# Will this change to a Trainium2 kernel pass its check?

The kernel runs 3 model parts in a row (tinystar, lstm, stablelm) on the 8 cores of one Trainium2 chip. It is written with Tile and Bass and kept as a source tree under src/, which a build step joins into one file. The check builds it, runs it in the instruction-level simulator with the race detector on, and compares the outputs with a reference. The source before the change passes.

## The change

~~~diff
--- a/src/common/consts.py
+++ b/src/common/consts.py
@@ -2,7 +2,7 @@
 from src.common.order import Section
 from src.common.types import BF16, F32, P, Act, Alu
 class Consts:
-    def __init__(self, lanes, arena, first):
+    def __init__(self, lanes, arena, first, rows):
         nc = lanes.nc
         region = arena.region("const")
         self.ident = region.take("ident", [P, P], BF16)
@@ -24,10 +24,12 @@
             n = s.dve.mark(nc.vector.memset(self.minus_half[:], -0.5))
             s.act.wait(s.dve, n)
             self.table(s, Act.Exp)
+            for t in rows:
+                s.dve.mark(nc.vector.memset(t[:], 0.0))
             s.dve.wait(s.pool, made)
             s.dve.mark(nc.vector.tensor_copy(self.ident[:], ident32[:]))
             s.done(s.pool, count, ident32)
-            s.done(s.dve, self.ident, self.ones, self.minus_half, ident32)
+            s.done(s.dve, self.ident, self.ones, self.minus_half, ident32, *rows)
     def load_core(self, s):
         return s.load(self.loaded, self.core[:], self.count[:, bass.ds(self.pid, 1)], self.core, self.count)
     def table(self, s, function):
--- a/src/duet.py
+++ b/src/duet.py
@@ -65,13 +65,13 @@
         return (
             (self.second_drive, self.pump(3), self.drive(1, low), self.turn(4)),
             (self.drive(1, high), self.own_inputs, self.columns, self.pump(3), self.drive(2, low), self.turn(2), self.decode.prepare),
-            (self.product(0), self.drive(2, (2,)), self.first_rows, self.pump(2), self.drive(2, (3,)), self.turned_rows(0), self.turn(4)),
+            (self.product(0), self.drive(2, (2,)), self.first_rows, self.drive(2, (3,)), self.turned_rows(0), self.turn(4)),
             (self.pump(3), self.drive(3, low + high), self.turn(2)),
-            (self.own_columns, self.pump(3), self.qkv(0), self.qkv(1), self.rotate),
+            (self.own_columns, self.pump(4), self.qkv(0), self.qkv(1), self.rotate),
             (self.pump(3), self.queries, self.product(1), self.scores(0), self.turned_rows(1), self.rows(0)),
-            (self.pump(3), self.product(2), self.scores(1), self.scores(2), self.rows(1), self.weigh(0), self.weigh(1), self.rows(2), self.spread(0), self.spread(1)),
+            (self.pump(4), self.product(2), self.scores(1), self.scores(2), self.rows(1), self.weigh(0), self.weigh(1), self.rows(2), self.spread(0), self.spread(1)),
             (self.pump(4), self.scores(3), self.rows(3), self.weigh(2), self.weigh(3), self.qkv(2), self.mixed(0), self.mixed(1), self.spread(2),
-             self.taken(0), self.spread(3), self.finished(0), self.mixed(2), self.mixed(3)),
+             self.taken(0), self.finished(0), self.spread(3), self.mixed(2), self.mixed(3)),
         )
     def sends(self):
         ls, sl, gather = self.ls, self.sl, self.exchange.gather
@@ -95,18 +95,18 @@
             else:
                 steps.run(lanes, arena, c, ls, n, self.exchange, pieces, sends)
         with Section(lanes, "mix") as s:
+            self.product(3)(s)
             self.taken(1)(s)
             self.finished(1)(s)
             self.turned_rows(2)(s)
         for half in range(2):
             self.exchange.gather(sl.mixall[half][:].rearrange("p r u b -> p r (u b)"), sl.mixt[half][:].rearrange("p u b -> p (u b)"))
-        output.run(lanes, arena, sl, 0)
         with Section(lanes, "rows") as s:
-            self.product(3)(s)
             self.turned_rows(3)(s)
             s.sp.wait(s.act, s.act.n)
         self.exchange.to_first(*(outputs.rows(ls, i) for i in range(2, 4)))
-        output.run(lanes, arena, sl, 1)
+        for half in range(2):
+            output.run(lanes, arena, sl, half)
         outputs.store_tokens()
         for i in range(1, 4):
             outputs.store_rows(i)
--- a/src/schedule.py
+++ b/src/schedule.py
@@ -41,13 +41,13 @@
     stream = Stream(lanes)
     def first(s, c):
         tinystar_load.first(s, ins, c, ts, lanes.dma())
-    c = Consts(lanes, arena, first)
+    c = Consts(lanes, arena, first, (*ts.rows, ls.b_in, sl.bias))
     outputs = Outputs(nc, outs, c.pid)
     stream.add(all_loads(ins, c, ts, ls, sl))
     keys, vectors = Keys(sl), [lanes.dma() for _ in range(2)]
     buffers = [*(t[:] for t in (*ts.kvall, *ts.htx, ts.partx, *ls.xt, *ls.state, sl.x, *sl.mixall, *sl.y2all)), *outputs.buffers()]
     with Exchange(tc, SENDS, buffers) as exchange:
         hand_over = lambda s, ready: lstm_start.turned(s, arena, c, ls, ready)
-        tinystar.run(lanes, arena, c, ts, stream, exchange, ins, vectors, (ls.b_in, sl.bias), ls.y0, hand_over, keys)
+        tinystar.run(lanes, arena, c, ts, stream, exchange, ins, vectors, ls.y0, hand_over, keys)
         Duet(lanes, arena, c, ls, sl, keys, stream, exchange, ins, vectors[0]).run(outputs)
 
--- a/src/tinystar/layers.py
+++ b/src/tinystar/layers.py
@@ -1,7 +1,7 @@
 from src.tinystar import attend, ffn, project, start
 from src.tinystar.config import E, LAYERS
-def run(lanes, arena, c, p, stream, exchange, ins, vectors, rows, y, tail, keys):
-    gap = start.run(lanes, arena, c, p, stream, ins, *vectors, (*p.rows, *rows))
+def run(lanes, arena, c, p, stream, exchange, ins, vectors, y, tail, keys):
+    gap = start.run(lanes, arena, c, p, stream, ins, *vectors)
     for l in range(LAYERS):
         project.run(lanes, arena, c, p, l)
         exchange.gather(p.kvall[l][:], p.kv[:])
--- a/src/tinystar/start.py
+++ b/src/tinystar/start.py
@@ -26,12 +26,10 @@
     s.done(s.dve, gap, p.mask, c.core)
     s.done(s.act, p.maskt, arena.pairs[3])
     s.done(s.pe, arena.pairs[3])
-def run(lanes, arena, c, p, stream, ins, vectors, others, rows):
+def run(lanes, arena, c, p, stream, ins, vectors, others):
     nc = lanes.nc
     gap = arena.region("act", skip=36 * 1024).take("gap", [P, 2 * P], F32)
     gaps(nc, gap)
-    for t in rows:
-        nc.gpsimd.memset(t[:], 0.0)
     with Section(lanes, "start") as s:
         load.first_vectors(s, ins, p, 0, vectors, nc.scalar)
         stream.pump(s, 2)
~~~

## Review

The change moves memsets of the row tiles from gpsimd in start.py to the vector engine in consts.py, reorders duet.py steps and alters pump counts. common/order.py holds the Section class that consts.py imports. How do Section, mark, wait and done count and order engine work?

~~~text
$ cat -n src/common/order.py | sed -n '1,76p'
1	class Lane:
2	    def __init__(self, engine, sem):
3	        self.engine, self.sem, self.n, self.seen = engine, sem, 0, {}
4	    def mark(self, inst, by=1):
5	        inst.then_inc(self.sem, by)
6	        self.n += by
7	        return self.n
8	    def wait(self, other, n):
9	        if n > self.seen.get(other, 0):
10	            self.engine.wait_ge(other.sem, n)
11	            self.seen[other] = n
12	    def wait_self(self):
13	        self.wait(self, self.n)
14	class Lanes:
15	    def __init__(self, tc, dmas):
16	        nc = tc.nc
17	        self.tc, self.nc = tc, nc
18	        self.spare = [tc.alloc_semaphore(f"dma{i}") for i in range(dmas)]
19	        self.pe = Lane(nc.tensor, tc.alloc_semaphore("lane_pe"))
20	        self.act = Lane(nc.scalar, tc.alloc_semaphore("lane_act"))
21	        self.dve = Lane(nc.vector, tc.alloc_semaphore("lane_dve"))
22	        self.pool = Lane(nc.gpsimd, tc.alloc_semaphore("lane_pool"))
23	        self.sp = Lane(nc.sync, None)
24	        self.dmas = []
25	    def dma(self):
26	        lane = Lane(None, self.spare.pop(0))
27	        self.dmas.append(lane)
28	        return lane
29	class Section:
30	    def __init__(self, lanes, name):
31	        self.lanes, self.name, self.keys, self.credits, self.arrivals = lanes, name, {}, {}, {}
32	        self.ends, self.hands, self.banks = {}, [], {}
33	        self.pe, self.act, self.dve, self.pool, self.sp = lanes.pe, lanes.act, lanes.dve, lanes.pool, lanes.sp
34	    def _all(self):
35	        return [self.pe, self.act, self.dve, self.pool, self.sp, *self.lanes.dmas]
36	    def __enter__(self):
37	        for lane in self._all():
38	            lane.n, lane.seen = 0, {}
39	        self.guard = self.lanes.tc.tile_critical(name=self.name, done=self.keys)
40	        self.guard.__enter__()
41	        return self
42	    def done(self, lane, *tensors):
43	        self.banks.update({(lane, t.name): (lane.n, t) for t in tensors if t.name.startswith("banks")})
44	        self.ends.setdefault(lane, {}).update((t.name, t) for t in tensors if not t.name.startswith("banks"))
45	    def hand(self, lane, *tensors, skip=0):
46	        self.hands.append((lane, lane.n + skip, tensors))
47	    def alone(self, c, lane, *tensors):
48	        self.hand(lane, *tensors)
49	        lane.mark(lane.engine.copy(c.spark[:], c.minus_half[:]) if lane is self.act else lane.engine.engine_nop())
50	    def early(self, lane, *tensors):
51	        lane.engine.clobber_nop([lane.engine.lower_ap(t[:]) for t in tensors])
52	    def give(self, what, lane, n=None):
53	        self.credits.setdefault(what, []).append((lane, lane.n if n is None else n))
54	    def claim(self, lane, *what):
55	        for one in what:
56	            for other, n in self.credits.pop(one, ()):
57	                lane.wait(other, n)
58	    def arrived(self, lane, tensor):
59	        for dma, n in self.arrivals.get(tensor.name, ()):
60	            lane.wait(dma, n)
61	    def load(self, lane, out, in_, *tensors, engine=None, run=None):
62	        cap = {"max_dma_last_dim": run} if run else {}
63	        n = lane.mark((engine or self.lanes.nc.sync).dma_start(out=out, in_=in_, **cap), 16)
64	        if tensors:
65	            self.done(lane, *tensors)
66	        return n
67	    def __exit__(self, *args):
68	        if args[0] is None:
69	            for (lane, _), (n, bank) in self.banks.items():
70	                self.keys.setdefault((lane.sem, n), []).append(bank[:])
71	            for lane, n, tensors in self.hands:
72	                self.keys.setdefault((lane.sem, min(n, lane.n)), []).extend(t[:] for t in tensors)
73	            for lane in self._all():
74	                if lane.n:
75	                    self.keys.setdefault((lane.sem, lane.n), []).extend(t[:] for t in self.ends.get(lane, {}).values())
76	        return self.guard.__exit__(*args)
~~~

order.py lines 36 to 41 showed that each Section resets lane counts and opens a tile_critical; lines 67 to 75 fill its keys, with banks and the tensors of hand at the counts noted for them and the other tensors of done at the final counts. In src/duet.py the change swaps finished(0) and spread(3), moves product(3) and output.run for half 0, and shifts pump counts. In what order do the products, takes and finishes of Duet's pieces run before the change?

~~~text
$ cat -n src/duet.py | sed -n '1,80p'
1	from src.common import norm
2	from src.common.order import Section
3	from src.common.types import Act
4	from src.common.warm import warm
5	from src.lstm import cell, project, start, steps
6	from src.stablelm import attend, heads, load, output
7	class Duet:
8	    def __init__(self, lanes, arena, c, ls, sl, keys, stream, exchange, ins, vectors):
9	        self.lanes, self.arena, self.c, self.ls, self.sl, self.stream, self.exchange = lanes, arena, c, ls, sl, stream, exchange
10	        self.keys, self.decode = keys, attend.Decode(lanes.nc, arena, c, sl)
11	        self.own, self.vectors, self.ins = lanes.dma(), vectors, ins
12	    def turn(self, n):
13	        return lambda s: self.keys.turn(s, n)
14	    def pump(self, n):
15	        return lambda s: self.stream.pump(s, n)
16	    def drive(self, i, quarters, step=(0, 1)):
17	        return lambda s: cell.drive(s, self.arena, self.c, self.ls, i, quarters, step)
18	    def second_drive(self, s):
19	        self.drive(0, range(4), (1,))(s)
20	    def columns(self, s):
21	        load.columns(s, self.arena, self.c, self.sl, 4)
22	    def warm(self, n):
23	        def piece(s):
24	            warm(s, self.arena, 5, self.c.ident[:], self.ls.w_back[:, 0, :], n)
25	            s.done(s.pe, self.c.ident)
26	        return piece
27	    def own_inputs(self, s):
28	        project.own_columns(s, self.c, self.ls, s.dve)
29	    def product(self, i):
30	        return lambda s: project.product(s, self.arena, self.c, self.ls, i, 7)
31	    def turned_rows(self, i):
32	        return lambda s: project.turned(s, self.arena, self.c, self.ls, i, 7)
33	    def first_rows(self, s):
34	        project.first_rows(s, self.arena, self.c, self.ls, 6)
35	    def statistics(self, s):
36	        heads.statistics(s, self.sl)
37	    def own_columns(self, s):
38	        load.own_input(s, self.c, self.sl, self.own)
39	    def qkv(self, part):
40	        return lambda s: heads.project(s, self.arena, self.c, self.sl, part)
41	    def rotate(self, s):
42	        heads.rotate(s, self.sl)
43	    def queries(self, s):
44	        heads.spread(s, self.arena, self.c, self.sl, self.decode)
45	    def scores(self, g):
46	        return lambda s: self.decode.scores(s, g)
47	    def rows(self, *groups):
48	        return lambda s: self.decode.rows(s, *groups)
49	    def weigh(self, g):
50	        return lambda s: self.decode.weigh(s, g)
51	    def spread(self, g):
52	        return lambda s: self.decode.spread(s, g)
53	    def mixed(self, g):
54	        return lambda s: self.decode.mix(s, g)
55	    def taken(self, half):
56	        def piece(s):
57	            self.decode.take(s, 2 * half)
58	            self.decode.take(s, 2 * half + 1)
59	            self.decode.new_weights(s, half)
60	        return piece
61	    def finished(self, half):
62	        return lambda s: self.decode.finish(s, half)
63	    def pieces(self):
64	        low, high = (0, 1), (2, 3)
65	        return (
66	            (self.second_drive, self.pump(3), self.drive(1, low), self.turn(4)),
67	            (self.drive(1, high), self.own_inputs, self.columns, self.pump(3), self.drive(2, low), self.turn(2), self.decode.prepare),
68	            (self.product(0), self.drive(2, (2,)), self.first_rows, self.pump(2), self.drive(2, (3,)), self.turned_rows(0), self.turn(4)),
69	            (self.pump(3), self.drive(3, low + high), self.turn(2)),
70	            (self.own_columns, self.pump(3), self.qkv(0), self.qkv(1), self.rotate),
71	            (self.pump(3), self.queries, self.product(1), self.scores(0), self.turned_rows(1), self.rows(0)),
72	            (self.pump(3), self.product(2), self.scores(1), self.scores(2), self.rows(1), self.weigh(0), self.weigh(1), self.rows(2), self.spread(0), self.spread(1)),
73	            (self.pump(4), self.scores(3), self.rows(3), self.weigh(2), self.weigh(3), self.qkv(2), self.mixed(0), self.mixed(1), self.spread(2),
74	             self.taken(0), self.spread(3), self.finished(0), self.mixed(2), self.mixed(3)),
75	        )
76	    def sends(self):
77	        ls, sl, gather = self.ls, self.sl, self.exchange.gather
78	        rows = lambda i: lambda: self.exchange.to_first(self.outputs.rows(ls, i))
79	        tokens, store = lambda: self.outputs.tokens(self.exchange, ls), self.outputs
80	        return ((), (), (lambda: gather(sl.x[:], ls.first[:]),), (), (rows(0),), (), (rows(1), lambda: store.store_rows(0)), (tokens,))
~~~

duet.py lines 64 to 75 give the pieces: spread(3) stands before finished(0) on line 74, which the change swaps. What do lines 81 to 116 do with product(3), output.run and the sends?

~~~text
$ cat -n src/duet.py | sed -n '81,116p'
81	    def run(self, outputs):
82	        self.outputs = outputs
83	        lanes, arena, c, ls, sl = self.lanes, self.arena, self.c, self.ls, self.sl
84	        start.send_inputs(ls, self.exchange)
85	        with Section(lanes, "start_state") as s:
86	            start.start_state(s, arena, c, ls)
87	            c.table(s, Act.Exp)
88	            load.small(s, self.ins, sl, self.vectors)
89	            self.keys.turn(s, 6)
90	        for n, (pieces, sends) in enumerate(zip(self.pieces(), self.sends())):
91	            if n == 3:
92	                steps.run(lanes, arena, c, ls, n, self.exchange, pieces, sends, (self.statistics,), lambda: norm.power(lanes, c, sl))
93	                with Section(lanes, "centre") as s:
94	                    heads.turned(s, arena, c, sl)
95	            else:
96	                steps.run(lanes, arena, c, ls, n, self.exchange, pieces, sends)
97	        with Section(lanes, "mix") as s:
98	            self.taken(1)(s)
99	            self.finished(1)(s)
100	            self.turned_rows(2)(s)
101	        for half in range(2):
102	            self.exchange.gather(sl.mixall[half][:].rearrange("p r u b -> p r (u b)"), sl.mixt[half][:].rearrange("p u b -> p (u b)"))
103	        output.run(lanes, arena, sl, 0)
104	        with Section(lanes, "rows") as s:
105	            self.product(3)(s)
106	            self.turned_rows(3)(s)
107	            s.sp.wait(s.act, s.act.n)
108	        self.exchange.to_first(*(outputs.rows(ls, i) for i in range(2, 4)))
109	        output.run(lanes, arena, sl, 1)
110	        outputs.store_tokens()
111	        for i in range(1, 4):
112	            outputs.store_rows(i)
113	        self.exchange.to_first(*((sl.y2all[half][rows], sl.y2[half][rows], lambda r, half=half, rows=rows: sl.y2all[half][rows, r, :])
114	                                 for half, rows in enumerate((slice(0, 64), slice(64, 128)))))
115	        for half in range(2):
116	            outputs.store_last(sl.y2all[half], half)
~~~

duet.py lines 97 to 109 put product(3) after output.run(0) and before turned_rows(3); the change runs product(3) ahead of turned_rows(2), and both take bank 7. Do product and turned of lstm/project.py share a tile or bank whose product(2) result is still unread?

~~~text
$ cat -n src/lstm/project.py | sed -n '1,43p'
1	import concourse.bass as bass
2	from src.common import moves
3	from src.common.types import P, Act
4	from src.lstm.config import AHEAD, FT, KT, PER, SEQS
5	def own_columns(s, c, p, lane):
6	    for i, n in enumerate(AHEAD):
7	        src = p.xt[i][:].rearrange("p r (n f b) -> p n f r b", f=FT, b=PER)[:, :, bass.ds(c.pid % FT, 1)]
8	        out = p.xown[:, i:i + n, :].rearrange("p n (f r b) -> p n f r b", f=1, r=8)
9	        lane.mark((s.lanes.nc.scalar.copy if lane is s.act else s.lanes.nc.vector.tensor_copy)(out, src))
10	    s.done(lane, p.xown, *p.xt)
11	def product(s, arena, c, p, i, bank):
12	    nc = s.lanes.nc
13	    ps = arena.bank(bank)[:, 0:2 * SEQS]
14	    s.claim(s.pe, bank)
15	    for k in range(KT):
16	        nc.tensor.matmul(ps, lhsT=p.w_own[:, k, :], rhs=p.state[i][:, :, k, :], start=k == 0, stop=False)
17	    last = nc.tensor.matmul(ps, lhsT=c.ident[:], rhs=p.xown[:, 2 * i:2 * i + 2, :], start=False, stop=True)
18	    s.act.wait(s.pe, s.pe.mark(last))
19	    s.claim(s.act, "yt read")
20	    for t in range(2):
21	        out, src = p.yt[:, t, :].rearrange("p (b r) -> p r b", r=8), ps[:, t * SEQS:(t + 1) * SEQS].rearrange("p (r b) -> p r b", r=8)
22	        last = nc.scalar.activation(out, src, Act.Identity, bias=p.b_own[:, 0:1])
23	    n = s.act.mark(last)
24	    s.give(bank, s.act)
25	    s.give("yt", s.act, n)
26	    s.done(s.pe, p.w_own, p.state[i], p.xown, c.ident, arena.pairs[bank // 2])
27	    s.done(s.act, p.yt, p.b_own, arena.pairs[bank // 2])
28	def turned(s, arena, c, p, i, bank):
29	    ps = arena.bank16(bank)[0:SEQS, 0:2 * P]
30	    s.claim(s.pe, bank, "yt")
31	    n = moves.turn(s, c, ps, [p.yt[:, t, :] for t in range(2)])
32	    s.give("yt read", s.pe, n)
33	    s.give(bank, s.act, moves.copy_after(s, s.act, p.y1[i][:].rearrange("p t u -> p (t u)"), ps, (s.pe, n)))
34	    s.done(s.pe, p.yt, c.ident, arena.pairs[bank // 2])
35	    s.hand(s.act, p.y1[i])
36	    s.done(s.act, arena.pairs[bank // 2])
37	def first_rows(s, arena, c, p, bank):
38	    ps = arena.bank16(bank)[:, 0:P]
39	    s.claim(s.pe, bank, "yt")
40	    n = moves.turn(s, c, ps, [p.yt[:].rearrange("p t b -> p (t b)")[:, 0:P]])
41	    s.give(bank, s.dve, moves.copy_after(s, s.dve, p.first[:], ps, (s.pe, n)))
42	    s.done(s.pe, p.yt)
43	    s.hand(s.dve, p.first)
~~~

product (project.py lines 11 to 27) writes yt and turned (28 to 36) reads it, so product(3) ahead of turned_rows(2) overwrites product(2). Still open is spread(3) against finished(0): duet.py line 74 places taken(0), spread(3), finished(0), mixed(2) in one Section, and the change runs finished(0) before spread(3). Which tiles does spread use in stablelm/attend.py up to line 75, and which waits order them?

~~~text
$ cat -n src/stablelm/attend.py | sed -n '1,75p'
1	from src.common import moves
2	from src.common.types import P, Act, Alu, Axis
3	from src.stablelm.config import CHUNK, E, HEADS, OWN, PARTS, PER, SCALE
4	from src.stablelm.heads import regroup
5	SCORES = MIX = (4, 5, 0, 1)
6	class Decode:
7	    def __init__(self, nc, arena, c, p):
8	        self.nc, self.arena, self.c, self.p = nc, arena, c, p
9	        self.counts = {}
10	    def note(self, s, lane, *key):
11	        self.counts.setdefault((s, *key), []).append((lane, lane.n))
12	    def follow(self, s, lane, *key):
13	        for other, n in self.counts.get((s, *key), ()):
14	            lane.wait(other, n)
15	    def prepare(self, s):
16	        for t in (self.p.qx, *self.p.px):
17	            s.dve.mark(self.nc.vector.memset(t[:], 0.0))
18	        s.done(s.dve, self.p.qx, *self.p.px)
19	    def scores(self, s, g):
20	        nc, p, bank = self.nc, self.p, SCORES[g]
21	        s.claim(s.pe, bank)
22	        ps = self.arena.bank(bank)[:, 0:P].rearrange("p (h b) -> p h b", b=PER)
23	        for keys in p.keys[PARTS * g:PARTS * (g + 1)]:
24	            s.claim(s.pe, ("turned", keys.name))
25	        self.follow(s, s.pe, "queries")
26	        for b in range(g * PER, (g + 1) * PER):
27	            keys = p.keys[b // CHUNK]
28	            for t in range(2):
29	                last = nc.tensor.matmul(ps[:, :, b % PER], lhsT=keys[:, b % CHUNK, :, t], rhs=p.qx[:, t, :, b], start=b % PER + t == 0,
30	                                        stop=b % PER + t == PER, skip_group_check=True)
31	        s.pe.mark(last)
32	        self.note(s, s.pe, "scored", g)
33	        for keys in p.keys[PARTS * g:PARTS * (g + 1)]:
34	            s.give(keys.name, s.pe)
35	        s.done(s.pe, p.qx, self.arena.pairs[bank // 2], *p.keys[PARTS * g:PARTS * (g + 1)])
36	    def turned_scores(self, g):
37	        return self.arena.bank(SCORES[g])[:, P:2 * P]
38	    def rows(self, s, *groups):
39	        p, counts = self.p, []
40	        for g in groups:
41	            self.follow(s, s.act, "scored", g)
42	            counts.append(moves.copy(s, s.act, p.scores[:, g, :], self.arena.bank(SCORES[g])[:, 0:P]))
43	            s.done(s.act, p.scores, self.arena.pairs[SCORES[g] // 2])
44	        for g, n in zip(groups, counts):
45	            s.pe.wait(s.act, n)
46	            s.pe.mark(self.nc.tensor.transpose(self.turned_scores(g), p.scores[:, g, :], self.c.ident32[:]))
47	            self.note(s, s.pe, "rows", g)
48	            s.done(s.pe, p.scores, self.arena.pairs[SCORES[g] // 2], self.c.ident32)
49	    def weigh(self, s, g):
50	        nc, p, pair = self.nc, self.p, self.arena.pairs[SCORES[g] // 2]
51	        col = lambda i: p.stat[:, i, g:g + 1]
52	        self.follow(s, s.dve, "rows", g)
53	        s.dve.mark(nc.vector.reduce_max(col(1), self.turned_scores(g), axis=Axis.X))
54	        s.dve.wait_self()
55	        n = s.dve.mark(nc.vector.tensor_scalar(col(1), col(1), col(0), -SCALE, Alu.max, Alu.mult))
56	        s.act.wait(s.dve, n)
57	        s.act.mark(nc.scalar.activation(p.weights[:, g, :], self.turned_scores(g), Act.Exp, bias=col(1), scale=SCALE, accum_out=col(3)))
58	        s.act.mark(nc.scalar.activation(col(2), col(0), Act.Exp, bias=col(1), scale=SCALE))
59	        s.give(SCORES[g], s.act)
60	        self.note(s, s.act, "weighed", g)
61	        s.done(s.dve, p.stat, pair)
62	        s.done(s.act, p.stat, p.weights, pair)
63	    def spread(self, s, g):
64	        nc, p = self.nc, self.p
65	        col = lambda i: p.stat[:, i, g:g + 1]
66	        self.follow(s, s.dve, "weighed", g)
67	        s.dve.mark(nc.vector.tensor_tensor(col(4), col(3), col(2), Alu.add))
68	        s.dve.wait_self()
69	        s.dve.mark(nc.vector.reciprocal(col(4), col(4)))
70	        s.dve.wait_self()
71	        s.dve.mark(nc.vector.tensor_scalar(p.weights[:, g, :], p.weights[:, g, :], col(4), None, Alu.mult))
72	        s.dve.mark(nc.vector.tensor_tensor(col(5), col(2), col(4), Alu.mult))
73	        s.dve.wait_self()
74	        s.dve.mark(nc.vector.transpose(p.back[:, g, :], p.weights[:, g, :]))
75	        s.dve.wait_self()
~~~

The rest of spread, and take, finish and mix, stand in the second half of the file. What do lines 76 to 141 of stablelm/attend.py write, and on which banks?

~~~text
$ cat -n src/stablelm/attend.py | sed -n '76,141p'
76	        src = p.back[:, g, :].rearrange("p (r s b) -> p r s b", r=2, s=2)
77	        out = p.px[g][:].rearrange("p r (h s) b -> p h r s b", s=2)
78	        s.act.wait(s.dve, s.dve.n)
79	        for h in range(HEADS):
80	            rows = slice(h * PER, (h + 1) * PER)
81	            moves.copy(s, s.dve if h < 2 else s.act, out[rows, h], src[rows])
82	        for lane in (s.act, s.dve):
83	            self.note(s, lane, "spread", g)
84	            s.done(lane, p.stat, p.weights, p.back, p.px[g])
85	    def mix(self, s, g):
86	        nc, p, bank = self.nc, self.p, MIX[g]
87	        s.claim(s.pe, bank)
88	        self.follow(s, s.pe, "spread", g)
89	        ps = self.arena.bank(bank)[:, 0:8 * PER]
90	        for b in range(g * PER, (g + 1) * PER):
91	            values, at = p.values[b // CHUNK], b % PER * 8
92	            s.arrived(s.pe, values)
93	            for pair in range(2):
94	                last = nc.tensor.matmul(ps[:, at:at + 8], lhsT=values[:, b % CHUNK, pair * P:(pair + 1) * P], rhs=p.px[g][:, pair, :, b % PER],
95	                                        start=at == 0 and pair == 0, stop=b % PER == PER - 1 and pair == 1, skip_group_check=True)
96	        s.pe.mark(last)
97	        self.note(s, s.pe, "mixed", g)
98	        s.done(s.pe, p.px[g], self.arena.pairs[bank // 2], *p.values[PARTS * g:PARTS * (g + 1)])
99	    def take(self, s, g):
100	        p, pair = self.p, self.arena.pairs[MIX[g] // 2]
101	        src = self.arena.bank(MIX[g])[:, 0:8 * PER].rearrange("p (b h s) -> p s h b", h=HEADS, s=2)
102	        for t, lane in enumerate((s.act, s.dve)):
103	            rows = slice(t * E, (t + 1) * E)
104	            self.follow(s, lane, "mixed", g)
105	            moves.copy(s, lane, p.m1[rows, :, g * PER:(g + 1) * PER], src[rows, t])
106	            self.note(s, lane, "taken", g)
107	            s.give(MIX[g], lane)
108	            s.done(lane, p.m1, pair)
109	    def new_weights(self, s, half):
110	        rows = slice(half * 64, half * 64 + 64)
111	        for g in (2 * half, 2 * half + 1):
112	            self.follow(s, s.dve, "spread", g)
113	        s.dve.wait_self()
114	        s.claim(s.pe, 6)
115	        s.give(6, s.dve, regroup(s, self.p, self.arena.bank(6), self.p.stat[:, 5, :], self.p.stat[:, 6, :], half, rows))
116	    def finish(self, s, half):
117	        nc, p = self.nc, self.p
118	        rows = slice(half * 64, half * 64 + 64)
119	        for g in (2 * half, 2 * half + 1):
120	            self.follow(s, s.pe, "taken", g)
121	        s.claim(s.pe, 2 + half)
122	        ps = self.arena.bank(2 + half)[rows, 0:OWN]
123	        for h in range(HEADS):
124	            last = nc.tensor.matmul(ps[:, h * E:(h + 1) * E], lhsT=p.m1[:, h, rows], rhs=p.stack[:], start=h == 0, stop=h == 3, skip_group_check=True)
125	        n = s.pe.mark(last)
126	        heads = lambda t: t.rearrange("p (h e) -> p h e", e=E)
127	        new = heads(p.qkv[rows, 2 * OWN:])
128	        s.claim(s.dve, "qkv")
129	        s.dve.wait_self()
130	        s.dve.mark(nc.vector.tensor_tensor(heads(p.mix32[rows, :]), new, p.stat[rows, 6, :].unsqueeze(2).to_broadcast([64, HEADS, E]), Alu.mult))
131	        s.dve.wait_self()
132	        s.dve.wait(s.pe, n)
133	        n = s.dve.mark(nc.vector.tensor_tensor(p.mixb[rows, :], p.mix32[rows, :], ps, Alu.add))
134	        s.claim(s.pe, 7)
135	        s.pe.wait(s.dve, n)
136	        out = self.arena.bank16(7)[:, 0:P]
137	        n = moves.turn(s, self.c, out, [p.mixb[rows, u * P:(u + 1) * P] for u in range(2)], rows)
138	        s.give(7, s.dve, moves.copy_after(s, s.dve, p.mixt[half][:].rearrange("p u b -> p (u b)"), out, (s.pe, n)))
139	        s.done(s.pe, p.m1, p.stack, p.mixb, self.c.ident, self.arena.pairs[1], self.arena.pairs[3])
140	        s.alone(self.c, s.dve, p.mixt[half])
141	        s.done(s.dve, p.mix32, p.mixb, p.stat, p.qkv, self.arena.pairs[1], self.arena.pairs[3])
~~~

Each piece of Duet goes to steps.run with its sends. How does lstm/steps.py nest the pieces and sends with its own work?

~~~text
$ cat -n src/lstm/steps.py | sed -n '1,32p'
1	from src.common.order import Section
2	from src.common.warm import warm
3	from src.lstm import cell
4	def run(lanes, arena, c, p, n, exchange, pieces, after, ahead=(), power=None):
5	    i, t = divmod(n, 2)
6	    with Section(lanes, f"step{n}") as s:
7	        s.early(s.pe, arena.pairs[i % 2])
8	        if n == 0:
9	            state = p.h0t
10	            cell.back(s, arena, p, 0, 0, state)
11	            warm(s, arena, 4, c.ident[:], p.w_back[:, 0, :], 8)
12	            s.done(s.pe, c.ident)
13	            cell.drive(s, arena, c, p, 0, (0, 1, 2), (0,))
14	            most = s.pe.n
15	            cell.drive(s, arena, c, p, 0, (3,), (0,))
16	            ready = s.pe.n
17	            s.done(s.pe, state)
18	        else:
19	            state = p.state[(n - 1) // 2]
20	            most, ready = cell.back(s, arena, p, i, t, state[:, (n - 1) % 2])
21	            s.hand(s.pe, state)
22	        for piece in ahead:
23	            piece(s)
24	        cell.advance(s, arena, p, i, t, most, ready)
25	        s.sp.wait(s.dve, s.dve.n)
26	        for piece in pieces:
27	            piece(s)
28	    if power:
29	        power()
30	    exchange.gather(p.state[i][:, t], p.send[t][:])
31	    for piece in after:
32	        piece()
~~~

moves.copy_after carries the order of bank 7 between PE and ACT. What do the helpers of common/moves.py wait for and mark?

~~~text
$ cat -n src/common/moves.py | sed -n '1,15p'
1	from src.common.types import P
2	def turn(s, c, out, tiles, rows=slice(0, P)):
3	    n, at = rows.stop - rows.start, 0
4	    for t in tiles:
5	        cols = t.shape[-1]
6	        last = s.lanes.nc.tensor.transpose(out[0:cols, at:at + n], t, c.ident[rows, rows])
7	        at += n
8	    return s.pe.mark(last)
9	def copy(s, lane, out, in_):
10	    nc = s.lanes.nc
11	    return lane.mark((nc.scalar.copy if lane is s.act else nc.vector.tensor_copy)(out, in_))
12	def copy_after(s, lane, out, in_, *counts):
13	    for other, n in counts:
14	        lane.wait(other, n)
15	    return copy(s, lane, out, in_)
~~~

product(3) would overwrite yt before turned_rows(2) reads it, if nothing else saves product(2). Which lines of src/ name yt, y1 or turned_rows?

~~~text
$ grep -rnE '\byt\b|\by1\b|turned_rows|self\.product|project\.product|project\.turned' src
src/duet.py:30:        return lambda s: project.product(s, self.arena, self.c, self.ls, i, 7)
src/duet.py:31:    def turned_rows(self, i):
src/duet.py:32:        return lambda s: project.turned(s, self.arena, self.c, self.ls, i, 7)
src/duet.py:68:            (self.product(0), self.drive(2, (2,)), self.first_rows, self.pump(2), self.drive(2, (3,)), self.turned_rows(0), self.turn(4)),
src/duet.py:71:            (self.pump(3), self.queries, self.product(1), self.scores(0), self.turned_rows(1), self.rows(0)),
src/duet.py:72:            (self.pump(3), self.product(2), self.scores(1), self.scores(2), self.rows(1), self.weigh(0), self.weigh(1), self.rows(2), self.spread(0), self.spread(1)),
src/duet.py:100:            self.turned_rows(2)(s)
src/duet.py:105:            self.product(3)(s)
src/duet.py:106:            self.turned_rows(3)(s)
src/outputs.py:8:        self.y1 = [nc.dram_tensor(f"y1all{i}", [SEQS, 8, 2 * P], BF16) for i in range(STEPS // 2)]
src/outputs.py:10:        return [self.y0[:, :, :], *(t[:, :, :] for t in self.y1)]
src/outputs.py:14:        return self.y1[i][:, :, :], ls.y1[i][:].rearrange("b t u -> b (t u)"), lambda r: self.y1[i][:, r, :]
src/outputs.py:22:            self.nc.sync.dma_start(out=rows, in_=self.y1[i][:, :, k * P:(k + 1) * P], cond=self.pid < 1)
src/lstm/project.py:19:    s.claim(s.act, "yt read")
src/lstm/project.py:21:        out, src = p.yt[:, t, :].rearrange("p (b r) -> p r b", r=8), ps[:, t * SEQS:(t + 1) * SEQS].rearrange("p (r b) -> p r b", r=8)
src/lstm/project.py:25:    s.give("yt", s.act, n)
src/lstm/project.py:27:    s.done(s.act, p.yt, p.b_own, arena.pairs[bank // 2])
src/lstm/project.py:30:    s.claim(s.pe, bank, "yt")
src/lstm/project.py:31:    n = moves.turn(s, c, ps, [p.yt[:, t, :] for t in range(2)])
src/lstm/project.py:32:    s.give("yt read", s.pe, n)
src/lstm/project.py:33:    s.give(bank, s.act, moves.copy_after(s, s.act, p.y1[i][:].rearrange("p t u -> p (t u)"), ps, (s.pe, n)))
src/lstm/project.py:34:    s.done(s.pe, p.yt, c.ident, arena.pairs[bank // 2])
src/lstm/project.py:35:    s.hand(s.act, p.y1[i])
src/lstm/project.py:39:    s.claim(s.pe, bank, "yt")
src/lstm/project.py:40:    n = moves.turn(s, c, ps, [p.yt[:].rearrange("p t b -> p (t b)")[:, 0:P]])
src/lstm/project.py:42:    s.done(s.pe, p.yt)
src/lstm/plan.py:21:        self.yt = act.take("ls_yt", [P, 2, SEQS], BF16)
src/lstm/plan.py:22:        self.y1 = [act.take(f"ls_y1{i}", [SEQS, 2, P], BF16) for i in range(4)]
~~~

The grep over src/ shows yt taken as product's target at project.py line 21 (the listing has the write at 22) and turned at 31 and, for first_rows, at 40. The lines of src/ already decide the order of the yt accesses. Does the check on the changed kernel report the wrong rows, or does another fault stop it first?

## Verdict

1. The change moves the row memsets into consts, shifts pumps, swaps finished(0) with spread(3), runs product(3) first in "mix" and delays output 0.
2. Heaviest: ls_yt is one tile (lstm/plan.py 21). product(2) fills it in step 6 (duet.py 72), and its reader turned_rows(2) stands in "mix" (100). Before, product(3) ran later, in "rows" (105). Now product(3) rewrites yt first. "yt read" (project.py 19) has no credit in "mix", and turned waits for the new "yt" (25, 30). The order is clean, but y1[2] receives product(3), and outputs.py 14 names it for the send (duet.py 108).
3. Bank 7: product gives it (24), finish claims it (attend.py 134), turned claims it (30). That closes bank 7.
4. Swap: finish waits for "taken" (119-120) and for its own lane (129); spread(3) writes column 3 of stat rows 4 and 5, while finish reads row 6. That closes the swap.
5. Outcome: wrong values in row group 2.

Forecast: wrong values.

## The check

~~~text
tile_stack_tinystar_lstm_stablelm.py: 35 modules, 1679 lines
Relative error of output 0 in the simulator: 4.565e-03
Relative error of output 1 in the simulator: 5.658e-01
Relative error of output 2 in the simulator: 5.973e-03
E   AssertionError: relative error 5.658289e-01 > 2e-2 in output 1
E   assert 0.565828928141875 < 0.02
1 failed
~~~

## Finding the cause

The run named output 1 with relative error 0.566 against the bound 0.02, while outputs 0 and 2 stay near 0.005. Does check.log hold a message of the race detector, or the error of output 1 alone?

~~~text
$ grep -rnE 'Race|rror|conflict|uninit|eadlock|output 1' check.log
29:E   AssertionError: relative error 5.658289e-01 > 2e-2 in output 1
~~~

src/ now holds the changed kernel. In which order do product(3), taken(1), finished(1) and turned_rows(2) now stand in src/duet.py?

~~~text
$ cat -n src/duet.py | sed -n '64,116p'
64	        low, high = (0, 1), (2, 3)
65	        return (
66	            (self.second_drive, self.pump(3), self.drive(1, low), self.turn(4)),
67	            (self.drive(1, high), self.own_inputs, self.columns, self.pump(3), self.drive(2, low), self.turn(2), self.decode.prepare),
68	            (self.product(0), self.drive(2, (2,)), self.first_rows, self.drive(2, (3,)), self.turned_rows(0), self.turn(4)),
69	            (self.pump(3), self.drive(3, low + high), self.turn(2)),
70	            (self.own_columns, self.pump(4), self.qkv(0), self.qkv(1), self.rotate),
71	            (self.pump(3), self.queries, self.product(1), self.scores(0), self.turned_rows(1), self.rows(0)),
72	            (self.pump(4), self.product(2), self.scores(1), self.scores(2), self.rows(1), self.weigh(0), self.weigh(1), self.rows(2), self.spread(0), self.spread(1)),
73	            (self.pump(4), self.scores(3), self.rows(3), self.weigh(2), self.weigh(3), self.qkv(2), self.mixed(0), self.mixed(1), self.spread(2),
74	             self.taken(0), self.finished(0), self.spread(3), self.mixed(2), self.mixed(3)),
75	        )
76	    def sends(self):
77	        ls, sl, gather = self.ls, self.sl, self.exchange.gather
78	        rows = lambda i: lambda: self.exchange.to_first(self.outputs.rows(ls, i))
79	        tokens, store = lambda: self.outputs.tokens(self.exchange, ls), self.outputs
80	        return ((), (), (lambda: gather(sl.x[:], ls.first[:]),), (), (rows(0),), (), (rows(1), lambda: store.store_rows(0)), (tokens,))
81	    def run(self, outputs):
82	        self.outputs = outputs
83	        lanes, arena, c, ls, sl = self.lanes, self.arena, self.c, self.ls, self.sl
84	        start.send_inputs(ls, self.exchange)
85	        with Section(lanes, "start_state") as s:
86	            start.start_state(s, arena, c, ls)
87	            c.table(s, Act.Exp)
88	            load.small(s, self.ins, sl, self.vectors)
89	            self.keys.turn(s, 6)
90	        for n, (pieces, sends) in enumerate(zip(self.pieces(), self.sends())):
91	            if n == 3:
92	                steps.run(lanes, arena, c, ls, n, self.exchange, pieces, sends, (self.statistics,), lambda: norm.power(lanes, c, sl))
93	                with Section(lanes, "centre") as s:
94	                    heads.turned(s, arena, c, sl)
95	            else:
96	                steps.run(lanes, arena, c, ls, n, self.exchange, pieces, sends)
97	        with Section(lanes, "mix") as s:
98	            self.product(3)(s)
99	            self.taken(1)(s)
100	            self.finished(1)(s)
101	            self.turned_rows(2)(s)
102	        for half in range(2):
103	            self.exchange.gather(sl.mixall[half][:].rearrange("p r u b -> p r (u b)"), sl.mixt[half][:].rearrange("p u b -> p (u b)"))
104	        with Section(lanes, "rows") as s:
105	            self.turned_rows(3)(s)
106	            s.sp.wait(s.act, s.act.n)
107	        self.exchange.to_first(*(outputs.rows(ls, i) for i in range(2, 4)))
108	        for half in range(2):
109	            output.run(lanes, arena, sl, half)
110	        outputs.store_tokens()
111	        for i in range(1, 4):
112	            outputs.store_rows(i)
113	        self.exchange.to_first(*((sl.y2all[half][rows], sl.y2[half][rows], lambda r, half=half, rows=rows: sl.y2all[half][rows, r, :])
114	                                 for half, rows in enumerate((slice(0, 64), slice(64, 128)))))
115	        for half in range(2):
116	            outputs.store_last(sl.y2all[half], half)
~~~

The grep over src/ printed lines 8, 10, 14 and 22 of src/outputs.py for y1, and output 1 is the one that failed. Which output do the rows of y1 reach there?

~~~text
$ cat -n src/outputs.py | sed -n '1,25p'
1	from src.common.types import BF16, P
2	from src.lstm.config import SEQS, STEPS
3	from src.tinystar.config import D
4	class Outputs:
5	    def __init__(self, nc, outs, pid):
6	        self.nc, self.outs, self.pid = nc, outs, pid
7	        self.y0 = nc.dram_tensor("y0all", [P, 8, D], BF16)
8	        self.y1 = [nc.dram_tensor(f"y1all{i}", [SEQS, 8, 2 * P], BF16) for i in range(STEPS // 2)]
9	    def buffers(self):
10	        return [self.y0[:, :, :], *(t[:, :, :] for t in self.y1)]
11	    def tokens(self, exchange, ls):
12	        exchange.to_first((self.y0[:, :, :], ls.y0[:], lambda r: self.y0[:, r, :]))
13	    def rows(self, ls, i):
14	        return self.y1[i][:, :, :], ls.y1[i][:].rearrange("b t u -> b (t u)"), lambda r: self.y1[i][:, r, :]
15	    def store_tokens(self):
16	        self.nc.sync.dma_start(out=self.outs[0].rearrange("(i c) d -> i c d", c=8), in_=self.y0[:, :, :], max_dma_last_dim=512,
17	                               cond=self.pid < 1)
18	    def store_rows(self, i):
19	        for k in range(2):
20	            first = (2 * i + k) * SEQS
21	            rows = self.outs[1][first:first + SEQS, :].rearrange("b (r u) -> b r u", u=P)
22	            self.nc.sync.dma_start(out=rows, in_=self.y1[i][:, :, k * P:(k + 1) * P], cond=self.pid < 1)
23	    def store_last(self, y2, half):
24	        rows = slice(half * 64, half * 64 + 64)
25	        self.nc.sync.dma_start(out=self.outs[2][rows, :], in_=y2[rows].rearrange("b r n -> b (r n)"), cond=self.pid < 1)
~~~

outputs.py lines 18 to 22 store y1 into outs[1], the failed output; duet.py lines 98 to 101 hold product(3) first and turned_rows(2) last. The grep of check.log printed no race line. Does the check pass once turned_rows(2) reads yt before product(3) writes it?

The check reports relative error 0.566 in output 1, which outputs.py lines 18 to 22 fill from y1. The single tile ls_yt carries each product to its turn. product(2) writes it in step 6 (duet.py line 72). The change put product(3) at the head of the "mix" Section (line 98), while turned_rows(2) stayed last there (line 101). In this Section the claim of "yt read" (project.py line 19) finds no credit, so no claim there holds ACT back for the turn of product(2), and ACT overwrites product(2) after the matmuls of product(3) (line 18); turned_rows(2) then waits at line 30 for the "yt" of product(3) and turns that into y1[2]. Each access is ordered, so the race detector had nothing to name. turned_rows(3) in "rows" turns the same yt again: y1[2] and y1[3] carry the same product.

~~~diff
--- a/src/duet.py
+++ b/src/duet.py
@@ -95,10 +95,10 @@
             else:
                 steps.run(lanes, arena, c, ls, n, self.exchange, pieces, sends)
         with Section(lanes, "mix") as s:
+            self.turned_rows(2)(s)
             self.product(3)(s)
             self.taken(1)(s)
             self.finished(1)(s)
-            self.turned_rows(2)(s)
         for half in range(2):
             self.exchange.gather(sl.mixall[half][:].rearrange("p r u b -> p r (u b)"), sl.mixt[half][:].rearrange("p u b -> p (u b)"))
         with Section(lanes, "rows") as s:
~~~

The check likely passes. turned_rows(2) reads the yt of product(2) and gives "yt read" and bank 7, both of which product(3) claims before it writes; finish claims bank 7 after that. Output 1 likely falls below 0.02, near the other two outputs.

~~~text
tile_stack_tinystar_lstm_stablelm.py: 35 modules, 1679 lines
Relative error of output 0 in the simulator: 4.565e-03
Relative error of output 1 in the simulator: 4.891e-03
Relative error of output 2 in the simulator: 5.973e-03
1 passed
~~~

The fix was run again with one part left out at a time (lines of the changed kernel):
- src/duet.py:98: needed; without it: E   concourse.bass_interp.WorkerFailure: Worker process crashed during simulation: 5 (exit code 1)
- src/duet.py:101: needed; without it: E   AssertionError: relative error 5.658289e-01 > 2e-2 in output 1

## Why

The tile ls_yt is single: product (src/lstm/project.py line 22) writes it, turned reads it (line 31) and fills y1 (line 33). The change put product(3) at the head of the "mix" Section and left turned_rows(2) last there, so product(2)'s values were overwritten before their turn and y1[2] took product(3). The check named no race; output 1 had relative error 0.566. The patch moved turned_rows(2) ahead of product(3), nothing else, and that error fell to 4.891e-03. With the part at line 101 left out, turned_rows(2) also ran after product(3), and the error was 5.658289e-01 again. In the source before the change and in the version that passed, each product's turn into y1 preceded the next product's write of ls_yt; in the two runs with turned_rows(2) last in "mix", after product(3), output 1 was wrong.

Read before the verdict: src/common/order.py:1-76, src/duet.py:1-80, src/duet.py:81-116, src/lstm/project.py:1-43, src/stablelm/attend.py:1-75, src/stablelm/attend.py:76-141, src/lstm/steps.py:1-32, src/common/moves.py:1-15.
